# Will this change to a Trainium2 kernel pass its check?

The kernel runs 3 model parts in a row (fnetl, yuan, dsdec) on the 8 cores of one Trainium2 chip. It is written with Tile and Bass and kept as a source tree under src/, which a build step joins into one file. The check builds it, runs it in the instruction-level simulator with the race detector on, and compares the outputs with a reference. The source before the change passes.

## The change

~~~diff
--- a/src/dsdec/loads.py
+++ b/src/dsdec/loads.py
@@ -15,11 +15,9 @@
     return Load(place, kit.arena[place], kit.arena[place][:], kit.ins[name][:, :, :].rearrange("(k p) h e -> p k (h e)", k=KC))
 def first(kit):
     a, ins, out = kit.arena, kit.ins, []
-    for b in (2, 0, 1):
-        out += sequence(kit, b)
-    out += angles(kit) + [latent(kit, "WUK", "dsdec_w_uk"), latent(kit, "WUV", "dsdec_w_uv")]
-    out += layout.load(kit, "WQ3", "dsdec_w_q") + layout.load(kit, "WKV", "dsdec_w_kv")
-    return out + [Load("GCR", a["GCR"], a["GCR"][:, :], ins["dsdec_g_c"][:].unsqueeze(0).to_broadcast([3, 512]))]
+    out += sequence(kit, 2) + sequence(kit, 0) + angles(kit) + [latent(kit, "WUK", "dsdec_w_uk")]
+    out += layout.load(kit, "WQ3", "dsdec_w_q") + layout.load(kit, "WKV", "dsdec_w_kv") + sequence(kit, 1)
+    return out + [latent(kit, "WUV", "dsdec_w_uv"), Load("GCR", a["GCR"], a["GCR"][:, :], ins["dsdec_g_c"][:].unsqueeze(0).to_broadcast([3, 512]))]
 def rest(kit):
     a, ins = kit.arena, kit.ins
     out = layout.paired(layout.load(kit, "WG3", "dsdec_w_gate", 4), layout.load(kit, "WU3", "dsdec_w_up", 4))
--- a/src/fnetl/loads.py
+++ b/src/fnetl/loads.py
@@ -13,6 +13,6 @@
         for place, name in (("CD", "fnetl_cos_d"), ("SD", "fnetl_sin_d")):
             rows = ins[name][:, :].rearrange("(k p) f -> p k f", k=KP)
             out.append(Load(f"{place}{k}", a[place], a[place][:, k : k + 2, :], rows[:, k : k + 2, :]))
-    out += [constants.load_of(kit, "TABF", constants.tables())] + layout.load(kit, "WU1", "fnetl_w_m0up", 2)
+    out += layout.load(kit, "WU1", "fnetl_w_m0up", 2) + [constants.load_of(kit, "TABF", constants.tables())]
     return out + layout.load(kit, "WD1", "fnetl_w_m0down", 2)
 
--- a/src/fnetl/stage_ffn.py
+++ b/src/fnetl/stage_ffn.py
@@ -7,8 +7,7 @@
 GELU, ALU = mybir.ActivationFunctionType.Gelu_apprx_tanh, mybir.AluOpType
 ALL = 8 * HALF
 BIAS_BANK = 7
-EVEN_BANKS, AHEAD = (5, 6, 7, 0, 1, 2, 3, 4), 4
-FIRST_FOLDS = 4
+EVEN_BANKS, AHEAD = (5, 6, 7, 0, 1, 2, 3, 4), 6
 def residual(kit):
     nc, a, dve, pool = kit.nc, kit.arena, kit.dve, kit.pool
     both = a["STAT"][:, 0:KD]
@@ -83,25 +82,26 @@
 def even_up(kit):
     nc, a, pe, act, dve = kit.nc, kit.arena, kit.pe, kit.act, kit.dve
     with kit.section("fnetl_even_up") as s:
-        folds = FoldHalves(kit, ("WK", range(KD)), ("WQ", range(FIRST_FOLDS)))
-        up(kit, EVEN, (4, 5, 6, 7), lambda m: folds.steps(3))
-        kit.stream.feed(until="WV", after=(pe, 3))
+        folds = FoldHalves(kit, ("WK", range(KD)))
+        up(kit, EVEN, (4, 5, 6, 7), lambda m: folds.steps(2))
+        kit.stream.feed(until="WQ", after=(pe, 3))
         nc.scalar.preload_act_table_set(norm.TABLES)
         s.ends_all(pe, act)
         s.last()
         s.ends(pe, *a.get("IN1", "WU1"))
-        s.ends(act, *a.get("H1", "STAT", "WK", "WQ", "FOLD", "YGA"))
-        s.ends(dve, *a.get("YGA", "WK", "WQ", "FOLD"))
-def even_down_ahead(kit):
-    for m in range(0, AHEAD, 2):
+        s.ends(act, *a.get("H1", "STAT", "WK", "FOLD", "YGA"))
+        s.ends(dve, *a.get("YGA", "WK", "FOLD"))
+def even_down_ahead(kit, first, last):
+    for m in range(first, last, 2):
         pair = (m, m + 1)
         down_products(kit, EVEN, pair, [kit.arena.bank(EVEN_BANKS[n], ALL) for n in pair])
 def even_down(kit):
     a, pe, act, dve = kit.arena, kit.pe, kit.act, kit.dve
     with kit.section("fnetl_even_down") as s:
-        folds = FoldHalves(kit, ("WQ", range(FIRST_FOLDS, KD)))
-        down(kit, s, EVEN, EVEN_BANKS, made=AHEAD, meanwhile=lambda m: folds.steps(1))
-        kit.stream.feed(until="UP1:0", after=(pe, 2))
+        folds = FoldHalves(kit, ("WQ", range(KD)))
+        folds.steps(2)
+        down(kit, s, EVEN, EVEN_BANKS, made=AHEAD, meanwhile=lambda m: folds.steps(2))
+        kit.stream.feed(until="UP0:1", after=(pe, 1))
         s.ends_all(pe, act, dve)
         s.last()
         s.ends(pe, *a.get("H1", "WD1"))
--- a/src/fnetl/stage_norm.py
+++ b/src/fnetl/stage_norm.py
@@ -14,10 +14,10 @@
     with kit.section("fnetl_norm") as s:
         full = summed(kit, s, ODD, "SUM0", (0, 1))
         banks, sums = [[a.bank(bank, 4 * HALF)] for bank in (0, 1)], [a.bank(bank, HALF) for bank in (2, 3)]
-        count, rate = norm.centered(kit, full, banks, sums, vec(kit, "fnetl_g_b0"), tokens=HALF, meanwhile=lambda: stage_ffn.even_down_ahead(kit))
+        count, rate = norm.centered(kit, full, banks, sums, vec(kit, "fnetl_g_b0"), tokens=HALF, meanwhile=lambda: stage_ffn.even_down_ahead(kit, 0, 4))
         act.hold(nc.vector, count)
         dve.chain()
-        enter.run(kit, s, a["CV"][:, :, :HALF], rate, a.bank(4, HALF))
+        enter.run(kit, s, a["CV"][:, :, :HALF], rate, a.bank(4, HALF), lambda: stage_ffn.even_down_ahead(kit, 4, stage_ffn.AHEAD))
         s.last()
         s.ends(pe, *a.get("CB", "IDF", "X1R", "VB", "SQ", "SQ2", "ONES_B", "H1", "WD1"))
         s.ends(act, *a.get("VB", "VS", "CV", "SQ", "LNR", "Y0T", "EPS", "SQ2"))
--- a/src/fnetl/stage_rows.py
+++ b/src/fnetl/stage_rows.py
@@ -8,7 +8,7 @@
 def partial(kit):
     nc, a = kit.nc, kit.arena
     with kit.section("fnetl_dft") as s:
-        kit.stream.feed(until="TABF")
+        kit.stream.feed(until="WU1:0")
         rank = nc.scalar.partition_id()
         rows = kit.ins["fnetl_x"][bass.ds(rank // 2 * (2 * ROWS), 2 * ROWS), :].rearrange("(w p) f -> p w f", w=2)
         kit.stream.aside(nc.scalar, [constants.own_masks(kit, rank * 128), Load("XH", a["XH"], a["XH"][:], rows)], 0)
@@ -24,7 +24,7 @@
 def run(kit):
     nc, a, pe, act, dve, pool = kit.nc, kit.arena, kit.pe, kit.act, kit.dve, kit.pool
     with kit.section("fnetl_rows") as s:
-        kit.stream.feed(until="WU1:1", after=(pool, pool.tick(nc.gpsimd.nop())))
+        kit.stream.feed(until="TABF", after=(pool, pool.tick(nc.gpsimd.nop())))
         banks, full = dft.whole_sums(kit, s, lambda: constants.turn_vectors(kit, 5))
         count, rate = norm.centered(kit, full, banks, [a.bank(4, 80), a.bank(7, 80)], vec(kit, "fnetl_g_a0"), tokens=ROWS)
         act.hold(nc.vector, count)
--- a/src/yuan/enter.py
+++ b/src/yuan/enter.py
@@ -9,7 +9,7 @@
     dve.tick(nc.vector.tensor_tensor(cv, cv, norm.over(rate, KZ), MULT))
     dve.chain()
     return [dve.tick(nc.vector.tensor_tensor(out, cv, norm.along(vec(kit, "fnetl_b_b0"), ROWS), ADD)) for out in outs]
-def run(kit, s, cv, rate, total):
+def run(kit, s, cv, rate, total, meanwhile):
     nc, a, pe, act, dve = kit.nc, kit.arena, kit.pe, kit.act, kit.dve
     squares, z = a["SQ2"][:, 0:KZ, :], part_of(a["Y0T"][:], ODD)
     sent, made = scaled(kit, cv, rate, a["ZR"][:], z)
@@ -17,6 +17,7 @@
     dve.hold(nc.scalar, made)
     act.hold(nc.tensor, act.tick(nc.scalar.activation(squares, z, ACTF.Square)))
     pe.hold(nc.scalar, pe.tick(norm.column_sum(kit, total, squares)))
+    meanwhile()
     norm.inverse_rms(kit, total, ROWS, 1024, place=a["LNZ"])
     s.ends(act, a["LNZ"])
 
--- a/src/yuan/loads.py
+++ b/src/yuan/loads.py
@@ -8,7 +8,7 @@
         for c, name in enumerate(("yuan_cos", "yuan_sin"))
     ]
 def plan(kit):
-    out = layout.load(kit, "WK", "yuan_w_k") + layout.load(kit, "WQ", "yuan_w_q") + angles(kit)
+    out = layout.load(kit, "WK", "yuan_w_k") + angles(kit) + layout.load(kit, "WQ", "yuan_w_q")
     return out + layout.load(kit, "WV", "yuan_w_v") + gate_up(kit, 0)[:2] + layout.load(kit, "WO", "yuan_w_o")
 def gate_up(kit, half):
     gate, up = (layout.load(kit, f"{place}{half}", name, 2, 8 * half) for place, name in (("GATE", "yuan_w_gate"), ("UP", "yuan_w_up")))
~~~

## Review

Nothing has been read yet; the change reorders weight loads in fnetl, yuan and dsdec, and moves work of the even down projection earlier. Which files make up src/, so that the stream, arena and layout code can be found?

~~~text
$ wc -l src/*
     1 src/NAME
   206 src/build.py
    33 src/common/arena.py
    67 src/common/constants.py
    27 src/common/evacuate.py
    81 src/common/exchange.py
    15 src/common/fold.py
    19 src/common/kit.py
    14 src/common/layout.py
    13 src/common/lines.py
    53 src/common/norm.py
   170 src/common/plan.py
    33 src/common/section.py
    58 src/common/stream.py
    24 src/dsdec/config.py
    30 src/dsdec/loads.py
    42 src/dsdec/new_token.py
   117 src/dsdec/stage_attend.py
    46 src/dsdec/stage_cache.py
    82 src/dsdec/stage_ffn.py
    31 src/dsdec/stage_finish.py
    37 src/dsdec/stage_out.py
   109 src/dsdec/stage_queries.py
    23 src/fnetl/config.py
    84 src/fnetl/dft.py
    17 src/fnetl/loads.py
   109 src/fnetl/stage_ffn.py
    54 src/fnetl/stage_norm.py
    40 src/fnetl/stage_rows.py
     5 src/main.py
    94 src/schedule.py
   138 src/yuan/attend.py
    20 src/yuan/config.py
    21 src/yuan/enter.py
    19 src/yuan/loads.py
    36 src/yuan/prepare.py
    77 src/yuan/project.py
    23 src/yuan/stage_attention.py
    89 src/yuan/stage_ffn.py
    24 src/yuan/stage_finish.py
    37 src/yuan/stage_norm.py
  2218 total
~~~

The listing showed the files, among them src/common/stream.py with 58 lines, where feed and aside are likely defined. How does the stream issue loads, on which queues, and what does feed(until, after) wait for?

~~~text
$ cat -n src/common/stream.py | sed -n '1,58p'
1	from collections import namedtuple
2	RING = 7
3	Load = namedtuple("Load", "key target dst src")
4	Ticket = namedtuple("Ticket", "section sem value")
5	def kilobytes(load):
6	    return load.dst.free_nbytes() / 1024
7	class Stream:
8	    def __init__(self, tc):
9	        self.nc = tc.nc
10	        self.sems = [tc.alloc_semaphore(f"stream_{i}") for i in range(RING)]
11	        self.counts = [0] * RING
12	        self.turn = 0
13	        self.section = None
14	        self.group = []
15	        self.pending, self.tickets = [], {}
16	        self.sides = [tc.alloc_semaphore(f"stream_side{i}") for i in range(2)]
17	    def enter(self, section):
18	        self.section, self.counts = section, [0] * RING
19	    def plan(self, *lists):
20	        for loads in lists:
21	            self.pending += loads
22	    def feed(self, size=None, *, until=None, after=None):
23	        if after:
24	            after[0].hold(self.nc.sync, after[1])
25	        if until:
26	            size = sum(map(kilobytes, self.pending[: 1 + max(i for i, x in enumerate(self.pending) if x.key == until)]))
27	        while self.pending and size >= kilobytes(self.pending[0]) - 0.01:
28	            load = self.pending.pop(0)
29	            size -= kilobytes(load)
30	            self.start(load)
31	    def aside(self, engine, loads, lane):
32	        for load in loads:
33	            engine.dma_start(load.dst, load.src).then_inc(self.sides[lane], 16)
34	        for load in loads:
35	            self.section.at(self.sides[lane], 16 * len(loads), (load.target,))
36	            self.tickets[load.key] = [Ticket(self.section, self.sides[lane], 16 * len(loads))]
37	    def start(self, load):
38	        engine = self.nc.sync
39	        if self.group and self.group[-1].key != load.key:
40	            self.close()
41	        i = self.turn % RING
42	        if not self.group and self.counts[i]:
43	            engine.wait_ge(self.sems[i], self.counts[i])
44	        engine.dma_start(load.dst, load.src).then_inc(self.sems[i], 16)
45	        self.counts[i] += 16
46	        self.group.append(load)
47	    def close(self):
48	        if self.group:
49	            i = self.turn % RING
50	            self.section.at(self.sems[i], self.counts[i], {id(load.target): load.target for load in self.group}.values())
51	            self.tickets.setdefault(self.group[0].key, []).append(Ticket(self.section, self.sems[i], self.counts[i]))
52	            self.group = []
53	            self.turn += 1
54	    def hold(self, engine, *keys):
55	        self.close()
56	        for ticket in (t for key in keys for t in self.tickets[key]):
57	            if ticket.section is self.section:
58	                engine.wait_ge(ticket.sem, ticket.value)
~~~

The stream lines showed feed's loads on one queue on nc.sync with seven semaphores in turn, counts reset by enter, and feed(until) summing bytes of pending loads up to a key. The stream calls section.at to register a semaphore and value for a target. What do src/common/section.py lines do with at, ends, ends_all and last?

~~~text
$ cat -n src/common/section.py | sed -n '1,33p'
1	class Section:
2	    def __init__(self, kit, name):
3	        self.kit, self.done = kit, {}
4	        self.guard = kit.tc.tile_critical(name=name, done=self.done)
5	    def __enter__(self):
6	        for line in self.kit.lines:
7	            line.n = 0
8	        self.kit.arena.touched.clear()
9	        self.kit.arena.used.clear()
10	        self.kit.stream.enter(self)
11	        self.guard.__enter__()
12	        return self
13	    def ends(self, line, *tensors):
14	        self.at(line.sem, line.n, tensors)
15	    def ends_all(self, *lines):
16	        for line in lines:
17	            self.ends(line, *(self.kit.arena.banks[i] for i in sorted(self.kit.arena.touched)))
18	    def at(self, sem, value, tensors):
19	        self.done.setdefault((sem, value), []).extend(t[:] for t in tensors)
20	    def last(self):
21	        for line in self.kit.lines:
22	            if line.n:
23	                line.chain()
24	                line.tick(line.engine.nop())
25	                self.at(line.sem, line.n, ())
26	    def __exit__(self, *exc):
27	        self.kit.stream.close()
28	        listed = {t.name for tensors in self.done.values() for t in tensors}
29	        missing = {name for name in self.kit.arena.used if self.kit.arena.placed[name].name not in listed}
30	        assert exc[0] or not missing, f"done= leaves out {sorted(missing)}: the section would drain"
31	        for line in self.kit.lines:
32	            assert exc[0] or not line.n or (line.sem, line.n) in self.done, "last() is missing"
33	        return self.guard.__exit__(*exc)
~~~

The order in which the stages run and the streams are planned is still unknown. What order of stages does src/schedule.py set, and where are loads planned?

~~~text
$ cat -n src/schedule.py | sed -n '1,80p'
1	from src.common.exchange import gather, scatter, scatter_rows, scatter_tokens, to_partner, to_root
2	from src.common.kit import Kit
3	from src.dsdec import config as dsdec_config
4	from src.dsdec import loads as dsdec_loads
5	from src.dsdec import stage_attend, stage_cache, stage_out, stage_queries
6	from src.dsdec import stage_ffn as dsdec_ffn
7	from src.dsdec import stage_finish as dsdec_finish
8	from src.fnetl import config as fnetl_config
9	from src.fnetl import loads as fnetl_loads
10	from src.fnetl import stage_ffn, stage_norm, stage_rows
11	from src.yuan import config as yuan_config
12	from src.yuan import loads as yuan_loads
13	from src.yuan import prepare, stage_attention, stage_finish
14	from src.yuan import stage_ffn as yuan_ffn
15	from src.yuan import stage_norm as yuan_norm
16	def spec():
17	    return {**fnetl_config.SPEC, **yuan_config.SPEC, **dsdec_config.SPEC}
18	def flat(t):
19	    return t[:].rearrange("p m t -> p (m t)")
20	def run(tc, ins, outs):
21	    kit = Kit(tc, ins, outs)
22	    kit.stream.plan(
23	        fnetl_loads.plan(kit), yuan_loads.plan(kit), yuan_loads.gate_up(kit, 0)[2:], yuan_loads.gate_up(kit, 1),
24	        yuan_loads.down(kit), dsdec_loads.first(kit), dsdec_loads.rest(kit),
25	    )
26	    fnetl(kit)
27	    yuan(kit)
28	    dsdec(kit)
29	    assert not kit.stream.pending, kit.stream.pending[0].key
30	def halves(kit, name):
31	    return (gather(flat(kit.arena[f"{name}{part}"]), kit.arena[f"IN{part}"][:]) for part in range(2))
32	def scatter_parts(kit):
33	    return (scatter(kit.arena[f"OUT{part}"][:], kit.arena[f"SUM{part}"][:]) for part in range(2))
34	def store(kit, engine, out, rows):
35	    for _ in kit.exchange.on_root([engine.engine]):
36	        engine.dma_start(out, rows)
37	def fnetl(kit):
38	    a, exchange = kit.arena, kit.exchange
39	    stage_rows.partial(kit)
40	    exchange.send(to_partner(lambda rank: a["PS"][:, 1 - rank % 2], a["PX"][:]))
41	    stage_rows.run(kit)
42	    exchange.send(*halves(kit, "X1B"))
43	    stage_ffn.odd(kit)
44	    with exchange.over(*a.get("SUM0", "GZ", "RATEZ", "SUME")):
45	        exchange.send(scatter(a["OUT0"][:], a["SUM0"][:]))
46	        stage_ffn.even_up(kit)
47	        prepare.turn_angles(kit, (2, 3))
48	        stage_norm.run(kit)
49	        exchange.send(gather(flat(a["ZR"]), a["GZ"][:]), gather(a["LNZ"][:, 40:80], a["RATEZ"][:]))
50	        stage_ffn.even_down(kit)
51	        exchange.send(scatter(a["OUT1"][:], a["SUME"][:]))
52	def yuan(kit):
53	    a, exchange, send = kit.arena, kit.exchange, kit.exchange.send
54	    with exchange.over(*a.get("SUM0", "SUM1", "IN0", "IN1", "RATE")):
55	        stage_attention.run(kit)
56	        send(*scatter_parts(kit))
57	        stage_norm.even(kit)
58	        yuan_norm.run(kit)
59	        exchange.start(*halves(kit, "H2T"), gather(a["LNR"][:, 80:120], a["RATE"][:]))
60	        stage_norm.even_scaled(kit)
61	        stage_norm.rows(kit, 3)
62	        exchange.arrive(1, block=True)
63	        yuan_ffn.first(kit)
64	        exchange.arrive()
65	    send(to_root(a["Y0R"][:80, :], a["Y0G"][:], lambda r: a["Y0G"][:, r, :]))
66	    store(kit, kit.nc.gpsimd, kit.outs[0][:, :].rearrange("(r p) f -> p r f", r=8), a["Y0G"][:])
67	    yuan_ffn.run(kit)
68	    last_rows = [gather(flat(a[f"P24{part}"]), a[f"GX{part}"][:]) for part in range(2)]
69	    rows = [scatter(a[f"OUT{part}"][:], a[f"IN{part}"][:]) for part in range(2)]
70	    send(*(x for pair in zip(last_rows, rows) for x in pair))
71	def dsdec(kit):
72	    nc, a, send = kit.nc, kit.arena, kit.exchange.send
73	    stage_cache.run(kit)
74	    stage_queries.first(kit)
75	    stage_queries.run(kit)
76	    send(scatter_tokens(a["QS"][:], a["GQ"][:]))
77	    stage_attend.run(kit)
78	    kit.tc.no_sync_barrier()
79	    send(*(scatter_rows(a["CTX"][32 * b : 32 * b + 16, :], a["GC"][8 * b : 8 * b + 8]) for b in range(3)))
80	    stage_out.run(kit)
~~~

Banks 5, 6, 7, 0 were filled ahead before, and AHEAD of 6 adds banks 1 and 2, which fnetl_norm also uses. Hazards to work through: banks 1 and 2 in norm.centered, lost waits for WQ. Where do feed, hold of a stream key and aside occur?

~~~text
$ grep -rnE 'stream\.(feed|hold|aside|start|close|plan|tickets|pending)' src
src/schedule.py:22:    kit.stream.plan(
src/schedule.py:29:    assert not kit.stream.pending, kit.stream.pending[0].key
src/common/section.py:27:        self.kit.stream.close()
src/common/constants.py:41:    kit.stream.aside(engine, loads, 1)
src/common/constants.py:52:    kit.stream.hold(nc.vector, "MASKS")
src/common/constants.py:60:    kit.stream.hold(nc.tensor, "VECR")
src/fnetl/stage_rows.py:11:        kit.stream.feed(until="TABF")
src/fnetl/stage_rows.py:14:        kit.stream.aside(nc.scalar, [constants.own_masks(kit, rank * 128), Load("XH", a["XH"], a["XH"][:], rows)], 0)
src/fnetl/stage_rows.py:27:        kit.stream.feed(until="WU1:1", after=(pool, pool.tick(nc.gpsimd.nop())))
src/fnetl/stage_ffn.py:52:            kit.stream.hold(nc.tensor, f"WD1:{i}")
src/fnetl/stage_ffn.py:73:        kit.stream.feed(until="CSN", after=(pe, 2))
src/fnetl/stage_ffn.py:88:        kit.stream.feed(until="WV", after=(pe, 3))
src/fnetl/stage_ffn.py:104:        kit.stream.feed(until="UP1:0", after=(pe, 2))
src/fnetl/dft.py:12:    kit.stream.hold(nc.tensor, "CT")
src/fnetl/dft.py:27:    nc, a, pe, act, dve, hold = kit.nc, kit.arena, kit.pe, kit.act, kit.dve, kit.stream.hold
src/dsdec/stage_cache.py:22:            kit.stream.feed(**fed, after=(pe, pe.n))
src/dsdec/stage_attend.py:96:        kit.stream.feed(until="WD3", after=(kit.pool, kit.pool.tick(nc.gpsimd.nop())))
src/yuan/stage_ffn.py:39:        kit.stream.feed(until="GCR")
src/yuan/stage_ffn.py:42:        kit.stream.hold(nc.tensor, "GATE1:1", "UP1:1")
src/yuan/stage_ffn.py:62:        kit.stream.feed(until="WU3:0", after=(pe, full))
src/yuan/stage_ffn.py:83:        kit.stream.hold(nc.tensor, "WDN")
src/yuan/prepare.py:14:                kit.stream.hold(nc.scalar, place)
~~~

The centered function decides when banks 1 and 2 are last read before the second part of the even products. Which engine reads each bank in src/common/norm.py, and when does meanwhile run?

~~~text
$ cat -n src/common/norm.py | sed -n '1,53p'
1	from concourse import mybir
2	ACTF, ALU = mybir.ActivationFunctionType, mybir.AluOpType
3	TABLES = "natural_log_exp_and_others"
4	def over(ap, blocks):
5	    return ap.unsqueeze(1).to_broadcast([ap.shape[0], blocks, ap.shape[1]])
6	def along(ap, tokens):
7	    return ap.unsqueeze(2).to_broadcast([ap.shape[0], ap.shape[1], tokens])
8	def column_sum(kit, total, src, *, first=True, last=True):
9	    blocks = src.shape[1]
10	    for m in range(blocks):
11	        ins = kit.nc.tensor.matmul(total, kit.arena["ONES_B"][:], src[:, m, :], start=first and m == 0, stop=last and m == blocks - 1)
12	    return ins
13	def inverse_rms(kit, total, tokens, width, rows=128, place=None):
14	    nc, act, lnr = kit.nc, kit.act, place or kit.arena["LNR"]
15	    second = lnr.shape[1] // 2
16	    log, rate = lnr[:rows, :tokens], lnr[:rows, second : second + tokens]
17	    act.tick(nc.scalar.activation(log, total, ACTF.Ln, bias=kit.arena["EPS"][:rows], scale=1.0 / width))
18	    act.chain()
19	    return act.tick(nc.scalar.activation(rate, log, ACTF.Exp, scale=-0.5)), rate
20	def centered(kit, full, banks, sums, gain, *, tokens, width=1024, places=("VB", "VS", "CV", "SQ"), rates=None, meanwhile=None):
21	    nc, a, pe, act, dve = kit.nc, kit.arena, kit.pe, kit.act, kit.dve
22	    vb, vs, cv, sq = a.get(*places)
23	    half = lambda t, h: t[:, 4 * h : 4 * h + 4, :tokens]
24	    def out(line, copy, to, h):
25	        step = 4 // len(banks[h])
26	        for i, bank in enumerate(banks[h]):
27	            at = 4 * h + step * i
28	            ins = copy(to[:, at : at + step, :tokens], bank.rearrange("p (m t) -> p m t", m=step))
29	        return line.tick(ins)
30	    pe.hold(nc.scalar, full[0])
31	    low = out(act, nc.scalar.copy, vb, 0)
32	    moved = out(act, nc.scalar.copy, vs, 0)
33	    pe.hold(nc.vector, full[1])
34	    high = out(dve, nc.vector.tensor_copy, vb, 1)
35	    out(dve, nc.vector.tensor_copy, vs, 1)
36	    act.hold(nc.tensor, low)
37	    column_sum(kit, sums[0], half(vb, 0), last=False)
38	    dve.hold(nc.tensor, high)
39	    pe.hold(nc.vector, pe.tick(column_sum(kit, sums[0], half(vb, 1), first=False)))
40	    act.hold(nc.vector, moved)
41	    dve.chain()
42	    for h in range(2):
43	        minus = nc.vector.scalar_tensor_tensor(half(cv, h), over(sums[0], 4), -1.0 / width, half(vs, h), ALU.mult, ALU.add)
44	        dve.hold(nc.scalar, dve.tick(minus))
45	        act.hold(nc.tensor, act.tick(nc.scalar.activation(half(sq, h), half(cv, h), ACTF.Square)))
46	        ins = column_sum(kit, sums[1], half(sq, h), first=h == 0, last=h == 1)
47	    pe.hold(nc.scalar, pe.tick(ins))
48	    if meanwhile:
49	        meanwhile()
50	    for h in range(2):
51	        act.hold(nc.vector, act.n - 1 + h)
52	        dve.tick(nc.vector.tensor_tensor(half(cv, h), half(cv, h), along(gain[:, 4 * h : 4 * h + 4], tokens), ALU.mult))
53	    return inverse_rms(kit, sums[1], tokens, width, place=rates)
~~~

The even_down section now stops its feed at UP0:1, so GATE1:0 and UP1:0 stay pending, and the next feed listed is src/yuan/stage_ffn.py line 39, with a hold naming GATE1:1 and UP1:1. In which section do those lines stand, and what waits for GATE1:0 and UP1:0?

~~~text
$ cat -n src/yuan/stage_ffn.py | sed -n '1,80p'
1	from concourse import mybir
2	from src.common import evacuate, norm
3	from src.common.layout import cols
4	from src.yuan.config import FT, KD, LATE, ROWS, T
5	SILU, MULT = mybir.ActivationFunctionType.Silu, mybir.AluOpType.mult
6	BANKS = ((0, 1), (2, 3), (4, 5), (6, 7))
7	SHORT = FT[-1][1]
8	def outputs(kit, m):
9	    count, up_from = FT[m][1], 64 if FT[m][1] <= 64 else 0
10	    gate, up = (kit.arena.bank(bank, T) for bank in BANKS[m % 4])
11	    return gate[:count, :], up[up_from : up_from + count, :]
12	def products(kit, m, *quarters):
13	    a, (first, count), per = kit.arena, FT[m], KD // 4
14	    for quarter in quarters:
15	        half, at = quarter // 2, per * (quarter % 2)
16	        got = a[f"IN{half}"][:].rearrange("p r (k t) -> p r k t", k=KD // 2)
17	        for k in range(at, at + per):
18	            for out, name in zip(outputs(kit, m), ("GATE", "UP")):
19	                ins = kit.nc.tensor.matmul(
20	                    out, a[f"{name}{half}"][:, k, first : first + count], got[:, :, k, :],
21	                    start=quarter == 0 and k == 0, stop=quarter == 3 and k == at + per - 1,
22	                )
23	    return ins
24	def first(kit):
25	    pe = kit.pe
26	    with kit.section("yuan_ffn_first") as s:
27	        kit.pool.hold(kit.nc.sync, kit.pool.tick(kit.nc.gpsimd.nop()))
28	        for m in range(4):
29	            ins = products(kit, m, 0, 1)
30	        pe.hold(kit.nc.gpsimd, pe.tick(ins))
31	        kit.pool.tick(kit.nc.gpsimd.nop())
32	        s.last()
33	        s.ends(pe, *kit.arena.get("IN0", "GATE0", "UP0"))
34	        s.ends_all(pe)
35	def run(kit):
36	    nc, a, pe, act, dve = kit.nc, kit.arena, kit.pe, kit.act, kit.dve
37	    with kit.section("yuan_ffn") as s:
38	        made = []
39	        kit.stream.feed(until="GCR")
40	        for m in range(4):
41	            products(kit, m, 2)
42	        kit.stream.hold(nc.tensor, "GATE1:1", "UP1:1")
43	        for m, (_, count) in enumerate(FT):
44	            if m >= 4:
45	                dve.hold(nc.tensor, made[m - 4])
46	                products(kit, m, 0, 1, 2)
47	            full = pe.tick(products(kit, m, 3))
48	            (gate, up), scaled, gated = outputs(kit, m), a["GT"][:count, m % 2], a["SG"][:count, m % 2, :]
49	            pe.hold(nc.vector, full)
50	            rate = a["RATE"][:count].rearrange("p r t -> p (r t)")
51	            over = dve.tick(nc.vector.tensor_tensor(scaled[:, 0, :], gate, rate, MULT))
52	            dve.tick(nc.vector.tensor_tensor(scaled[:, 1, :], up, rate, MULT))
53	            dve.hold(nc.scalar, over)
54	            act.hold(nc.vector, act.tick(nc.scalar.activation(gated, scaled[:, 0, :], SILU)))
55	            dve.chain()
56	            if m == len(FT) - 1:
57	                nc.vector.tensor_tensor(a["HID"][64 : 64 + count, m, :], gated, scaled[:, 1, :], MULT)
58	            made.append(dve.tick(nc.vector.tensor_tensor(a["HID"][:count, m, :], gated, scaled[:, 1, :], MULT)))
59	        s.ends(act, a["GT"])
60	        s.ends(dve, *a.get("GT", "RATE"))
61	        s.ends(pe, *a.get("IN0", "IN1", "GATE0", "UP0", "GATE1", "UP1"))
62	        kit.stream.feed(until="WU3:0", after=(pe, full))
63	        nc.scalar.preload_act_table_set(norm.TABLES)
64	        def product(blocks, outs):
65	            for m, out in zip(blocks, outs):
66	                for k in range(len(FT) - 1):
67	                    if m == 0:
68	                        dve.hold(nc.tensor, made[k])
69	                    nc.tensor.matmul(out, a["WDN"][:, k, cols(m)], a["HID"][:, k, :], start=k == 0, stop=False)
70	            if blocks[0] == 0:
71	                dve.hold(nc.tensor, made[-1])
72	            return [
73	                nc.tensor.matmul(out, a["WDN"][half, len(FT) - 1, cols(m)], a["HID"][half, len(FT) - 1, :], start=False, stop=True)
74	                for half, m, out in zip((slice(0, SHORT), slice(64, 64 + SHORT)), blocks, outs)
75	            ]
76	        def last_rows(part):
77	            act.hold(nc.vector)
78	            dve.chain()
79	            late = a[f"OUT{part}"][:, 7, :].rearrange("p (m t) -> p m t", m=8)[:, :, LATE:]
80	            dve.tick(nc.vector.tensor_tensor(a[f"P24{part}"][:], late, a["XM"][:, 8 * part : 8 * part + 8, :], mybir.AluOpType.add))
~~~

The diff shows only part of src/yuan/loads.py, and the keys of gate_up decide what the even_down feed takes. In which order are WK, WQ, WV, GATE, UP and WO planned?

~~~text
$ cat -n src/yuan/loads.py | sed -n '1,19p'
1	from src.common import layout
2	from src.common.stream import Load
3	from src.yuan.config import HID
4	def angles(kit):
5	    csn = kit.arena["CSN"]
6	    return [
7	        Load("CSN", csn, csn[:, c], kit.ins[name][:, :].rearrange("(i p) e -> p i e", i=4))
8	        for c, name in enumerate(("yuan_cos", "yuan_sin"))
9	    ]
10	def plan(kit):
11	    out = layout.load(kit, "WK", "yuan_w_k") + layout.load(kit, "WQ", "yuan_w_q") + angles(kit)
12	    return out + layout.load(kit, "WV", "yuan_w_v") + gate_up(kit, 0)[:2] + layout.load(kit, "WO", "yuan_w_o")
13	def gate_up(kit, half):
14	    gate, up = (layout.load(kit, f"{place}{half}", name, 2, 8 * half) for place, name in (("GATE", "yuan_w_gate"), ("UP", "yuan_w_up")))
15	    return layout.paired(gate, up)
16	def down(kit):
17	    wd, src = kit.arena["WDN"], kit.ins["yuan_w_down"]
18	    out = [Load("WDN", wd, wd[:, k, :], src[128 * k : 128 * k + 128, :]) for k in range(5)]
19	    return out + [Load("WDN", wd, wd[at : at + HID - 640, 5, :], src[640:HID, :]) for at in (0, 64)]
~~~

gate_up builds its loads with layout.load and layout.paired, and neither has been read. How do they split a tensor and name the parts?

~~~text
$ cat -n src/common/layout.py | sed -n '1,14p'
1	from src.common.stream import Load
2	def cols(block):
3	    return slice(128 * block, 128 * block + 128)
4	def load(kit, place, name, pieces=1, first=0):
5	    a, src = kit.arena[place], kit.ins[name]
6	    blocks = a.shape[1]
7	    whole, step = src[:, :].rearrange("(k p) f -> p k f", p=128), blocks // pieces
8	    keys = [f"{place}:{i}" for i in range(pieces)] if pieces > 1 else [place]
9	    return [
10	        Load(key, a, a[:, i : i + step, :], whole[:, first + i : first + i + step, :])
11	        for key, i in zip(keys, range(0, blocks, step))
12	    ]
13	def paired(first, second):
14	    return [one for pair in zip(first, second) for one in pair]
~~~

In fnetl_norm the products into banks 1 and 2 are now the last matmuls on PE without a tick, followed by the nop of Section.last. Does anything in docs/ state whether a nop or matmul on an engine completes in program order?

~~~text
$ grep -rnE 'in order|in-order|program order|pipelin|nop' docs
(library or docs, not printed)
~~~

src/yuan/stage_ffn.py shows that quarter 2 reads GATE1 and UP1 before line 42, which holds just GATE1:1 and UP1:1, and the grep for feed and hold showed no other hold of GATE1:0 or UP1:0. How a critical section with done= treats its own accesses decides whether a lost hold is covered by Tile. Do the docs pages on Tile state which waits a section gets at entry and which it must place itself?

~~~text
$ grep -rnE tile_critical docs/trainium-docs/programming-models
(library or docs, not printed)
~~~

Line 118 of docs/trainium-docs/programming-models/02-tile.md, to which the grep pointed, says that Tile adds no waits between the instructions of a section body. What do the lines after it say on entry waits and on a pair whose completion is counted by a nop?

~~~text
$ cat -n docs/trainium-docs/programming-models/02-tile.md | sed -n '116,178p'
(library or docs, not printed)
~~~

Lines 118 and 168 to 169 of 02-tile.md, read last, say that Tile adds no waits between the instructions of a body and that the kernel has to order those against each other; they do not say what a nop's count covers for earlier matmuls, so that point stays open. Does the changed kernel fail in yuan_ffn, where GATE1:0 and UP1:0 lose their ordering?

## Verdict

1. The change reorders loads, fills banks 1 and 2 ahead in fnetl_norm, and ends the even_down feed at UP0:1 instead of UP1:0 (stage_ffn.py line 104).
2. Pending order is GATE0:0, UP0:0, WO, GATE0:1, UP0:1, GATE1:0, UP1:0 (schedule.py lines 23-24, yuan/loads.py lines 12-15). GATE1:0 and UP1:0 therefore stay pending until the next feed, yuan/stage_ffn.py line 39.
3. Before, they were loaded in fnetl_even_down, and the done entry of that section let Tile order PE in yuan_ffn after them.
4. Now their DMA writes and the PE reads stand in one body, between whose instructions Tile adds no waits. Quarter 2 (lines 40-41) reads GATE1 and UP1 from block 0 on, on PE, before line 42, which holds GATE1:1 and UP1:1 alone. The grep for feed and hold showed no other hold of these keys. This hazard fires.
5. Banks 1 and 2: the new products follow PE's wait for Square in enter.run, which follows the DVE readers in centered; overwriting is closed. Whether the nop of Section.last covers the unticked matmuls is open.
6. WQ is loaded in the earlier section, so Tile orders it.
7. Step 4 weighs most: likely a data race.

Forecast: data race.

## The check

~~~text
tile_stack_fnetl_yuan_dsdec.py: 39 modules, 2051 lines
E   concourse.bass_interp.WorkerRaceCondition: Worker process crashed during simulation: 1 (exit code 1), 2 (exit code 1), 3 (exit code 1), 4 (exit code 1), 5 (exit code 1), 6 (exit code 1), 7 (exit code 1), 8 (exit code 1)
E   Worker 1 raised bass_rust.PsumBankConflict: PSUM bank conflict (core 0): Activation READ(bank1) and the earlier PE WRITE(bank1) both use PSUM bank 1, partitions 0-31, and nothing orders them: the earlier instruction is PE instruction #343 and engine Activation is only synchronized with PE instructions through #337. Two engines may not access one 2048-byte PSUM bank within the same 32-partition quadrant at the same time, reads included and whether or not their bytes overlap (here partitions 0-127 on PE and 0-127 on Activation): the bank is one single-ported RAM per partition and the hardware does not arbitrate. On trn2 the NEFF runs to completion and NRT reports TRAINIUM_NC_ERROR_TYPE_PSUM_COLLISION (NRT_EXEC_COMPLETED_WITH_ERR, code 1004), a colliding read can return corrupted data and a colliding Activation or DVE write is mostly dropped; measured for every pairing of a PE write, an Activation read or write and a DVE read or write in one block, clean across quadrants and across banks. Order the two with a semaphore wait, or put them on different banks. (neuron-cc's scheduler fen
E   Prior Instruction I-1121 :  PE Matmult out=[dt.float32@bank1_set:[[512, 128], [1, 320]]] in=[dt.bfloat16@timed_kernel/H1_773_set+2240:[[2560, 128], [1, 320]], dt.bfloat16@timed_kernel/WD1_100_set+3584:[[4096, 128], [1, 128]]] start_tensor_calc=False stop_tensor_calc=True tile_size=(128, 128) tile_position=(0, 0)  layer=timed_kernel
E   Current Instruction I-1173 : ACT TensorCopy out=[dt.bfloat16@timed_kernel/OUT1_1154_set+160:[[2560, 128], [320, 8], [1, 40]]] in=[dt.float32@bank1_set:[[512, 128], [1, 320]]]  update:S[line_act]++1 layer=timed_kernel
E   Prior WRITE AP: PhysicalAccessPattern(ap=[[512, 128], [1, 320]], offset=0, dtype=dt.float32, dynamic_ap_info=None, memref='bank1', memsetref='bank1_set', shape_register=None, bass_ap=None)
E   Current READ AP: PhysicalAccessPattern(ap=[[512, 128], [1, 320]], offset=0, dtype=dt.float32, dynamic_ap_info=None, memref='bank1', memsetref='bank1_set', shape_register=None, bass_ap=None)
E   Prior Instruction Traceback:
E     File "test_sim_stack_fnetl_yuan_dsdec.py", line 1161, in test_tile_stack_fnetl_yuan_dsdec
E       _rtest()
E     File "test_sim_stack_fnetl_yuan_dsdec.py", line 867, in test_tile_stack_fnetl_yuan_dsdec
E       _ret = tile_stack_fnetl_yuan_dsdec_kernel(tc, ins, outs)
E     File "src/main.py:5, in tile_stack_fnetl_yuan_dsdec_kernel
E       schedule__run(tc, ins, outs)
E     File "src/schedule.py:26, in schedule__run
E       schedule__fnetl(kit)
E     File "src/schedule.py:48, in schedule__fnetl
E       fnetl_stage_norm__run(kit)
E     File "src/fnetl/stage_norm.py:20, in fnetl_stage_norm__run
E       yuan_enter__run(kit, s, a["CV"][:, :, :fnetl_config__HALF], rate, a.bank(4, fnetl_config__HALF), lambda: fnetl_stage_ffn__even_down_ahead(kit, 4, fnetl_stage_ffn__AHEAD))
E     File "src/yuan/enter.py:20, in yuan_enter__run
E       meanwhile()
E     File "src/fnetl/stage_norm.py:20, in <lambda>
E       yuan_enter__run(kit, s, a["CV"][:, :, :fnetl_config__HALF], rate, a.bank(4, fnetl_config__HALF), lambda: fnetl_stage_ffn__even_down_ahead(kit, 4, fnetl_stage_ffn__AHEAD))
E     File "src/fnetl/stage_ffn.py:97, in fnetl_stage_ffn__even_down_ahead
E       fnetl_stage_ffn__down_products(kit, fnetl_config__EVEN, pair, [kit.arena.bank(fnetl_stage_ffn__EVEN_BANKS[n], fnetl_stage_ffn__ALL) for n in pair])
E     File "src/fnetl/stage_ffn.py:56, in fnetl_stage_ffn__down_products
E       ins = nc.tensor.matmul(out, a["WD1"][:, k, common_layout__cols(m)], hidden[:, k, :], start=k == 0, stop=k == fnetl_config__KF - 1)
E   Current Instruction Traceback:
E     File "test_sim_stack_fnetl_yuan_dsdec.py", line 1161, in test_tile_stack_fnetl_yuan_dsdec
E       _rtest()
E     File "test_sim_stack_fnetl_yuan_dsdec.py", line 867, in test_tile_stack_fnetl_yuan_dsdec
E       _ret = tile_stack_fnetl_yuan_dsdec_kernel(tc, ins, outs)
E     File "src/main.py:5, in tile_stack_fnetl_yuan_dsdec_kernel
E       schedule__run(tc, ins, outs)
E     File "src/schedule.py:26, in schedule__run
E       schedule__fnetl(kit)
E     File "src/schedule.py:50, in schedule__fnetl
E       fnetl_stage_ffn__even_down(kit)
E     File "src/fnetl/stage_ffn.py:103, in fnetl_stage_ffn__even_down
E       fnetl_stage_ffn__down(kit, s, fnetl_config__EVEN, fnetl_stage_ffn__EVEN_BANKS, made=fnetl_stage_ffn__AHEAD, meanwhile=lambda m: folds.steps(2))
...
E       common_evacuate__by_receiver(kit, s, fnetl_config__KD, banks, product, per_part=fnetl_config__KD, tokens=fnetl_config__HALF, part=part, made=made, after_pair=meanwhile)
E     File "src/common/evacuate.py:19, in common_evacuate__by_receiver
E       left.append((line, line.tick(copy(to[:, :, m % per_part, :], out.rearrange("p (s t) -> p s t", s=8)))))
E   (The other workers' errors are in this exception's `raised`, and on stderr.)
1 failed
~~~

## Finding the cause

The race fired on bank 1 in fnetl_norm and fnetl_even_down, the point that had stayed open, and not yet on GATE1. Does check.log name any other tensor, bank or kind of conflict raised by the other workers?

~~~text
$ grep -rnE 'RaceCondition|BankConflict|uninitialized|potentially conflicting|GATE1|UP1|Worker [0-9]+ raised' check.log
541:E   concourse.bass_interp.WorkerRaceCondition: Worker process crashed during simulation: 1 (exit code 1), 2 (exit code 1), 3 (exit code 1), 4 (exit code 1), 5 (exit code 1), 6 (exit code 1), 7 (exit code 1), 8 (exit code 1)
542:E   Worker 1 raised bass_rust.PsumBankConflict: PSUM bank conflict (core 0): Activation READ(bank1) and the earlier PE WRITE(bank1) both use PSUM bank 1, partitions 0-31, and nothing orders them: the earlier instruction is PE instruction #343 and engine Activation is only synchronized with PE instructions through #
~~~

The traceback reaches the earlier write, line 56 of src/fnetl/stage_ffn.py, through the call on line 97. What do lines 80 to 109 of the changed file hold, in particular the return value that even_down_ahead drops?

~~~text
$ cat -n src/fnetl/stage_ffn.py | sed -n '80,109p'
80	        s.ends(act, *a.get("H1", "STAT"))
81	        s.ends(dve, *a.get("STAT", "VECB"))
82	def even_up(kit):
83	    nc, a, pe, act, dve = kit.nc, kit.arena, kit.pe, kit.act, kit.dve
84	    with kit.section("fnetl_even_up") as s:
85	        folds = FoldHalves(kit, ("WK", range(KD)))
86	        up(kit, EVEN, (4, 5, 6, 7), lambda m: folds.steps(2))
87	        kit.stream.feed(until="WQ", after=(pe, 3))
88	        nc.scalar.preload_act_table_set(norm.TABLES)
89	        s.ends_all(pe, act)
90	        s.last()
91	        s.ends(pe, *a.get("IN1", "WU1"))
92	        s.ends(act, *a.get("H1", "STAT", "WK", "FOLD", "YGA"))
93	        s.ends(dve, *a.get("YGA", "WK", "FOLD"))
94	def even_down_ahead(kit, first, last):
95	    for m in range(first, last, 2):
96	        pair = (m, m + 1)
97	        down_products(kit, EVEN, pair, [kit.arena.bank(EVEN_BANKS[n], ALL) for n in pair])
98	def even_down(kit):
99	    a, pe, act, dve = kit.arena, kit.pe, kit.act, kit.dve
100	    with kit.section("fnetl_even_down") as s:
101	        folds = FoldHalves(kit, ("WQ", range(KD)))
102	        folds.steps(2)
103	        down(kit, s, EVEN, EVEN_BANKS, made=AHEAD, meanwhile=lambda m: folds.steps(2))
104	        kit.stream.feed(until="UP0:1", after=(pe, 1))
105	        s.ends_all(pe, act, dve)
106	        s.last()
107	        s.ends(pe, *a.get("H1", "WD1"))
108	        s.ends(act, *a.get("WQ", "FOLD", "YGA"))
109	        s.ends(dve, *a.get("YGA", "WQ", "FOLD"))
~~~

The traceback names line 20 of src/yuan/enter.py, where meanwhile runs after the last PE tick. Which lines of the changed src/yuan/enter.py stand around it?

~~~text
$ cat -n src/yuan/enter.py | sed -n '1,22p'
1	from concourse import mybir
2	from src.common import norm
3	from src.common.constants import vec
4	from src.fnetl.config import ODD, part_of
5	from src.yuan.config import KZ, ROWS
6	ACTF, ADD, MULT = mybir.ActivationFunctionType, mybir.AluOpType.add, mybir.AluOpType.mult
7	def scaled(kit, cv, rate, *outs):
8	    nc, dve = kit.nc, kit.dve
9	    dve.tick(nc.vector.tensor_tensor(cv, cv, norm.over(rate, KZ), MULT))
10	    dve.chain()
11	    return [dve.tick(nc.vector.tensor_tensor(out, cv, norm.along(vec(kit, "fnetl_b_b0"), ROWS), ADD)) for out in outs]
12	def run(kit, s, cv, rate, total, meanwhile):
13	    nc, a, pe, act, dve = kit.nc, kit.arena, kit.pe, kit.act, kit.dve
14	    squares, z = a["SQ2"][:, 0:KZ, :], part_of(a["Y0T"][:], ODD)
15	    sent, made = scaled(kit, cv, rate, a["ZR"][:], z)
16	    s.at(dve.sem, sent, [a["ZR"]])
17	    dve.hold(nc.scalar, made)
18	    act.hold(nc.tensor, act.tick(nc.scalar.activation(squares, z, ACTF.Square)))
19	    pe.hold(nc.scalar, pe.tick(norm.column_sum(kit, total, squares)))
20	    meanwhile()
21	    norm.inverse_rms(kit, total, ROWS, 1024, place=a["LNZ"])
22	    s.ends(act, a["LNZ"])
~~~

The hazard on GATE1:0 and UP1:0 in yuan_ffn lies later than the section that stopped the run. Do lines 35 to 43 of the changed src/yuan/stage_ffn.py still hold just GATE1:1 and UP1:1 after quarter 2?

~~~text
$ cat -n src/yuan/stage_ffn.py | sed -n '35,48p'
35	def run(kit):
36	    nc, a, pe, act, dve = kit.nc, kit.arena, kit.pe, kit.act, kit.dve
37	    with kit.section("yuan_ffn") as s:
38	        made = []
39	        kit.stream.feed(until="GCR")
40	        for m in range(4):
41	            products(kit, m, 2)
42	        kit.stream.hold(nc.tensor, "GATE1:1", "UP1:1")
43	        for m, (_, count) in enumerate(FT):
44	            if m >= 4:
45	                dve.hold(nc.tensor, made[m - 4])
46	                products(kit, m, 0, 1, 2)
47	            full = pe.tick(products(kit, m, 3))
48	            (gate, up), scaled, gated = outputs(kit, m), a["GT"][:count, m % 2], a["SG"][:count, m % 2, :]
~~~

Lines 35 to 43 of src/yuan/stage_ffn.py still hold just GATE1:1 and UP1:1 after quarter 2, and every conflict found in check.log is the one on bank 1. Does a tick on the ahead products, together with a hold on GATE1:0 and UP1:0, let the check pass?

The message names PE writing bank 1 (line 56 of src/fnetl/stage_ffn.py, reached through its line 97 from line 20 of src/yuan/enter.py) and Activation reading it in fnetl_even_down (evacuate.py line 19). With made=6, by_receiver takes no hold for blocks 0 to 5 and relies on the done count of fnetl_norm. The new meanwhile() puts blocks 4 and 5 behind the last PE tick, column_sum on line 19, and even_down_ahead ticks nothing. Section.last then chains on that older tick and counts a nop, which does not cover the matmuls: Activation is synchronized through #337, and the write is #343. The same change, ending the even_down feed at UP0:1, also moves GATE1:0 and UP1:0 into yuan_ffn, where quarter 2 reads them unheld, so the patch holds them too.

~~~diff
--- a/src/fnetl/stage_ffn.py
+++ b/src/fnetl/stage_ffn.py
@@ -94,7 +94,7 @@
 def even_down_ahead(kit, first, last):
     for m in range(first, last, 2):
         pair = (m, m + 1)
-        down_products(kit, EVEN, pair, [kit.arena.bank(EVEN_BANKS[n], ALL) for n in pair])
+        kit.pe.tick(down_products(kit, EVEN, pair, [kit.arena.bank(EVEN_BANKS[n], ALL) for n in pair])[-1])
 def even_down(kit):
     a, pe, act, dve = kit.arena, kit.pe, kit.act, kit.dve
     with kit.section("fnetl_even_down") as s:
--- a/src/yuan/stage_ffn.py
+++ b/src/yuan/stage_ffn.py
@@ -37,6 +37,7 @@
     with kit.section("yuan_ffn") as s:
         made = []
         kit.stream.feed(until="GCR")
+        kit.stream.hold(nc.tensor, "GATE1:0", "UP1:0")
         for m in range(4):
             products(kit, m, 2)
         kit.stream.hold(nc.tensor, "GATE1:1", "UP1:1")
~~~

The check likely passes: the last PE count of fnetl_norm then covers the products in banks 1 and 2, and PE in yuan_ffn waits for the loads of GATE1:0 and UP1:0 before quarter 2. The remaining risk is the reordered dsdec loads, whose queue waits were not read.

~~~text
tile_stack_fnetl_yuan_dsdec.py: 39 modules, 2052 lines
Relative error of output 0 in the simulator: 3.311e-03
Relative error of output 1 in the simulator: 6.543e-03
Relative error of output 2 in the simulator: 7.509e-03
1 passed
~~~

The fix was run again with one part left out at a time (lines of the changed kernel):
- src/fnetl/stage_ffn.py:97: needed; without it: E   concourse.bass_interp.WorkerRaceCondition: Worker process crashed during simulation: 1 (exit code 1), 2 (exit code 1), 3 (exit code 1), 4 (exit code 1), 5 (exit code 1), 6 (exit code 1), 7 (exit c
- src/yuan/stage_ffn.py:40: needed; without it: E   concourse.bass_interp.WorkerRaceCondition: Worker process crashed during simulation: 1 (exit code 1), 2 (exit code 1), 3 (exit code 1), 5 (exit code 1), 6 (exit code 1), 7 (exit code 1)

## Why

The change loses two orderings. It moves the products into banks 1 and 2 from fnetl_even_down into fnetl_norm, behind column_sum, the last ticked PE instruction in src/yuan/enter.py; only Section.last follows. The first check raised PsumBankConflict on bank 1: Activation's read in fnetl_even_down was synchronized with PE through #337, and the write was #343. Ending the even_down feed at UP0:1 also moves GATE1:0 and UP1:0 into yuan_ffn, where quarter 2 reads them unheld. The patched kernel passed; leaving out tick or hold gave WorkerRaceCondition, cut before any tile is named, so the tiles behind the hold rest on the code.

In the versions that passed, the last ahead product or a later PE instruction was ticked before Section.last; the bank 1 conflict came where only Section.last followed.

Read before the verdict: src/common/stream.py:1-58, src/common/section.py:1-33, src/schedule.py:1-80, src/common/norm.py:1-53, src/yuan/stage_ffn.py:1-80, src/yuan/loads.py:1-19, src/common/layout.py:1-14, docs/trainium-docs/programming-models/02-tile.md:116-178.
